# Will this change to a Trainium2 kernel pass its check?

The kernel runs 3 model parts in a row (bitnet, griffin, tinyllama) on the 8 cores of one Trainium2 chip. It is written with Tile and Bass and kept as a source tree under src/, which a build step joins into one file. The check builds it, runs it in the instruction-level simulator with the race detector on, and compares the outputs with a reference. The source before the change passes.

## The change

~~~diff
--- a/src/common/stream.py
+++ b/src/common/stream.py
@@ -1,6 +1,6 @@
 from concourse import bass
 from src.common.lines import Line, section
-RING = 8
+RING, DEPTH = 8, 4
 SHARE = 16384
 THIN = 4096
 def near_far(f, t, src, view, cols=slice(None), out=slice(None)):
@@ -17,7 +17,7 @@
         self.turn = 0
         self.fine = False
     def issue(self, s, loads, after=None, engine=None, share=SHARE):
-        landed = []
+        landed, flight = [], []
         engine = engine or self.f.nc.sync
         if after and loads:
             engine.wait_ge(after[0].sem, after[1])
@@ -27,7 +27,9 @@
             if line.at:
                 engine.wait_ge(line.sem, line.at)
             for out, src in (piece for part in parts for piece in self.pieces(*part, share)):
-                line.up(engine.dma_start(out=out, in_=src), 16)
+                if self.fine and len(flight) == DEPTH:
+                    engine.wait_ge(*flight.pop(0))
+                flight.append((line.sem, line.up(engine.dma_start(out=out, in_=src), 16)))
             s.finish(line, line.at, tensor)
             landed.append((line, line.at))
         return landed
--- a/src/schedule.py
+++ b/src/schedule.py
@@ -34,7 +34,7 @@
     f.vectors = f.place("vector", vectors.PLAN)
     with f.tc.manual_schedule(engines=ORDERED):
         bitnet(f, m, b, w, g, gw, e)
-        returned = griffin(f, b, g, gw, e, t, tw)
+        returned = griffin(f, b, g, gw, e, t, tw, griffin_loads.hidden(f, gw))
         tinyllama(f, e, t, tw, *returned)
 def bitnet(f, m, b, w, g, gw, e):
     hidden, lower = bitnet_loads.gate_weights(f, w), bitnet_loads.down_weights(f, w)
@@ -83,6 +83,7 @@
         wire.hops(pieces, STAGGERED)
         prepare.run(f, g)
         warm.wait(f, "hid", 8)
+        f.stream.load("behind_hid", griffin_loads.hidden(f, gw)[:2], behind=[b.remG])
         down.run(f, b, w, g)
         halves(wire, (g.xG0, g.xG1), (g.z0, g.z1), "s0 s1 r0 r1 h0 h1 q0 q1", rows=((g.stats0, g.row0), (g.stats1, g.row1)))
         down.run_rest(f, b, w)
@@ -101,21 +102,20 @@
     pieces = [Piece(landing, source[:]) for landing, source in zip(landings, sources)]
     pieces += [Piece(landing, row[:1, :], place=lambda t, r: t[r % 4 : r % 4 + 1]) for landing, row in rows]
     wire.hops(pieces, [("shrq".index(step[0]) % 2 + 1, int(step[1]) + 2 * (step[0] in "rq")) for step in order.split()], **home)
-def griffin(f, b, g, w, e, t, tw):
+def griffin(f, b, g, w, e, t, tw, hidden):
     k, _ = tiny_loads.past(f, e)
-    hidden = griffin_loads.hidden(f, w)
     with gather(f, spreads=[g.uG0, g.uG1]) as wire:
-        f.stream.load("behind_x0", griffin_loads.out(f, w) + hidden[:1], behind=g.xG1, share=THIN)
+        f.stream.load("behind_x0", griffin_loads.out(f, w) + hidden[2:3], behind=g.xG1)
         branches.run(f, g, w)
         halves(wire, (g.uG0, g.uG1), (g.u0, g.u1), "s0 h0 s1 h1")
         warm.wait(f, "u", 8, bank=1)
     with gather(f, spreads=[g.mG0, g.mG1, g.zG0, g.zG1, g.stats0, g.stats1], hops=2) as wire:
-        f.stream.load("behind_u", hidden[1:3], behind=g.uG1, share=THIN)
+        f.stream.load("behind_u", hidden[3:] + griffin_loads.down(f, w)[:1], behind=g.uG1)
         gates.run(f, g, w)
         halves(wire, (g.mG0, g.mG1), (g.m0, g.m1), "s0 h0 s1 h1")
         f.ids.read(f.nc.scalar)
         warm.wait(f, "m", 12)
-        f.stream.load("behind_m", hidden[3:], behind=g.mG1, share=THIN)
+        f.stream.load("behind_m", griffin_loads.down(f, w)[1:], behind=g.mG1, share=THIN)
         griffin_mix_out.run(f, g, w, b.y, 0)
         griffin_mix_out.run(f, g, w, b.y, 1)
         halves(wire, (g.zG0, g.zG1), (g.zz0, g.zz1), "s0 h0 s1 h1 r0 r1 q0 q1", rows=((g.stats0, g.row0), (g.stats1, g.row1)))
@@ -123,13 +123,13 @@
     own, last = f.place("griffin_back", griffin_back.PLAN), griffin_back.landing(f)
     hidG = (g.hidG10, g.hidG11, g.hidG00, g.hidG01)
     with gather(f, spreads=[*hidG, t.xG, e.stats], hops=2) as wire:
-        f.stream.load("behind_z1", [k] + griffin_loads.down(f, w) + tiny_loads.queries(f, tw)[:1], behind=g.zG1[:1])
+        f.stream.load("behind_z1", [k] + tiny_loads.queries(f, tw), behind=g.zG1[:1])
         griffin_gate_up.run(f, g, w)
         pieces = [Piece(landing, hid[:]) for landing, hid in zip(hidG, (g.hid10, g.hid11, g.hid00, g.hid01))]
         wire.hops(pieces, ((1, 0), (1, 1), (2, 0), (2, 1), (1, 2), (2, 2), (1, 3), (2, 3)))
         tiny_prepare.rotation(f, t)
         tiny_prepare.turn_keys(f, e, (0, 1, 2, 3), (1, 2, 3, 0))
-        late = tiny_loads.keys_values(f, tw) + tiny_loads.queries(f, tw)[1:] + tiny_loads.past(f, e)[1:]
+        late = tiny_loads.keys_values(f, tw) + tiny_loads.past(f, e)[1:]
         f.stream.load("behind_hid2", late, behind=[g.hidG11[0]])
         griffin_down.second(f, g, w, e)
         exchange(wire, (t.xG,), (e.z,), row=(e.stats, e.row))
~~~

## Review

The diff changes Stream.issue in src/common/stream.py so that flights are throttled at DEPTH 4 when self.fine is true. From that hunk: what do issue, load, pieces and fine do in the whole file?

~~~text
$ cat -n src/common/stream.py | sed -n '1,75p'
1	from concourse import bass
2	from src.common.lines import Line, section
3	RING = 8
4	SHARE = 16384
5	THIN = 4096
6	def near_far(f, t, src, view, cols=slice(None), out=slice(None)):
7	    half, parts = src.shape[0] // 2, []
8	    for other in (False, True):
9	        rows = src[bass.ds(f.ids.die(f.nc.sync, other) * half, half), cols]
10	        n = t.shape[1] // 2
11	        parts.append((t[:, n * other : n * (other + 1), out], view(rows)))
12	    return (t, parts)
13	class Stream:
14	    def __init__(self, f):
15	        self.f = f
16	        self.ring = [Line(f.tc, f"load{i}") for i in range(RING)]
17	        self.turn = 0
18	        self.fine = False
19	    def issue(self, s, loads, after=None, engine=None, share=SHARE):
20	        landed = []
21	        engine = engine or self.f.nc.sync
22	        if after and loads:
23	            engine.wait_ge(after[0].sem, after[1])
24	        for tensor, parts in loads:
25	            line = self.ring[self.turn % RING]
26	            self.turn += 1
27	            if line.at:
28	                engine.wait_ge(line.sem, line.at)
29	            for out, src in (piece for part in parts for piece in self.pieces(*part, share)):
30	                line.up(engine.dma_start(out=out, in_=src), 16)
31	            s.finish(line, line.at, tensor)
32	            landed.append((line, line.at))
33	        return landed
34	    def pieces(self, out, src, share):
35	        if not self.fine or len(out.shape) != 3 or out.shape[0] < 64:
36	            return [(out, src)]
37	        rows = out.shape[1]
38	        count = min(rows, max(1, round(rows * (out.shape[0] // 16 * out.shape[2] * 2) / share)))
39	        spans = [slice(rows * k // count, rows * (k + 1) // count) for k in range(count)]
40	        return [(out[:, span], src[:, span]) for span in spans]
41	    def load(self, name, loads, engine=None, behind=(), share=SHARE):
42	        with section(self.f, name) as s:
43	            if behind:
44	                sp = self.f.nc.sync
45	                sp.keepalive_nop([sp.lower_ap(t[:]) for t in behind])
46	            self.issue(s, loads, engine=engine, share=share)
47	            if behind:
48	                s.finish(self.ring[(self.turn - 1) % RING], self.ring[(self.turn - 1) % RING].at, *behind)
~~~

The lines show that every piece of one load adds 16 to one Line semaphore (line 30), and before the change the later wait was on the total only (lines 28, 31). The new wait takes an intermediate count while later pieces of the same Line may be in flight. Following Line from the import in line 2: where are Line and up defined, and where is fine used in src/?

~~~text
$ grep -rnE 'class Line|def section|def up|\.fine\b|stream\.issue|stream\.load|Line\(' src
src/schedule.py:41:    f.stream.load("bitnet_tokens", bitnet_loads.tokens(f, m), engine=f.nc.scalar)
src/schedule.py:42:    f.stream.load("bitnet_first", [vectors.first_load(f)])
src/schedule.py:45:    f.stream.load("bitnet_tables", bitnet_loads.tables(f, m), engine=f.nc.scalar)
src/schedule.py:50:    f.stream.load("bitnet_heads", bitnet_loads.heads(f, w))
src/schedule.py:53:    f.stream.fine = True
src/schedule.py:76:    f.stream.load("behind_z", lower + griffin_loads.branches(f, gw), behind=b.zG2[:1])
src/schedule.py:80:        f.stream.load("behind_gate", griffin_loads.gate_r(f, gw) + griffin_loads.gate_i(f, gw), share=THIN)
src/schedule.py:108:        f.stream.load("behind_x0", griffin_loads.out(f, w) + hidden[:1], behind=g.xG1, share=THIN)
src/schedule.py:113:        f.stream.load("behind_u", hidden[1:3], behind=g.uG1, share=THIN)
src/schedule.py:118:        f.stream.load("behind_m", hidden[3:], behind=g.mG1, share=THIN)
src/schedule.py:126:        f.stream.load("behind_z1", [k] + griffin_loads.down(f, w) + tiny_loads.queries(f, tw)[:1], behind=g.zG1[:1])
src/schedule.py:133:        f.stream.load("behind_hid2", late, behind=[g.hidG11[0]])
src/schedule.py:148:    f.stream.load("behind_x3", tiny_loads.out(f, w), behind=t.xG)
src/common/lines.py:2:class Line:
src/common/lines.py:5:    def up(self, inst, by=1):
src/common/lines.py:15:def section(f, name):
src/common/frame.py:11:        self.pe, self.act, self.dve, self.pool = (Line(tc, n) for n in ("pe", "act", "dve", "pool"))
src/common/stream.py:16:        self.ring = [Line(f.tc, f"load{i}") for i in range(RING)]
src/common/stream.py:18:        self.fine = False
src/common/stream.py:35:        if not self.fine or len(out.shape) != 3 or out.shape[0] < 64:
src/bitnet/attend.py:80:        f.stream.issue(s, rides)
~~~

The grep showed Line at src/common/lines.py:2, section at line 15, and fine set to True at src/schedule.py:53, ahead of the loads from line 76 on. Following those results: what does up return, and how is the count kept?

~~~text
$ cat -n src/common/lines.py | sed -n '1,60p'
1	from contextlib import contextmanager
2	class Line:
3	    def __init__(self, tc, name):
4	        self.sem, self.at = tc.alloc_semaphore(name), 0
5	    def up(self, inst, by=1):
6	        inst.then_inc(self.sem, by)
7	        self.at += by
8	        return self.at
9	class Section:
10	    def __init__(self):
11	        self.done = {}
12	    def finish(self, line, value, *tensors):
13	        self.done.setdefault((line.sem, value), []).extend(t[:] for t in tensors)
14	@contextmanager
15	def section(f, name):
16	    lines = f.engines + f.stream.ring
17	    for line in lines:
18	        line.at = 0
19	    s = Section()
20	    with f.tc.tile_critical(name=name, done=s.done):
21	        yield s
22	        for line in lines:
23	            if line.at:
24	                s.done.setdefault((line.sem, line.at), [])
~~~

The grep placed fine = True at src/schedule.py:53 and stream.load calls at lines 41 to 148. From the schedule.py hunks: in which order and gather sections do bitnet's loads lie around line 83, where behind_hid is added with remG?

~~~text
$ cat -n src/schedule.py | sed -n '28,104p'
28	SPECS = {**BITNET_SPEC, **GRIFFIN_SPEC, **TINYLLAMA_SPEC}
29	STAGGERED = ((1, 0), (1, 1), (2, 0), (1, 2), (2, 1), (1, 3), (2, 2), (2, 3))
30	def run(f):
31	    m, b, w = f.place("front", FRONT), f.place("back", BACK), f.place("bitnet_w", WEIGHTS)
32	    g, gw = f.place("griffin", GRIFFIN), f.place("griffin_w", GRIFFIN_WEIGHTS)
33	    e, t, tw = f.place("early", EARLY), f.place("late", LATE), f.place("tinyllama_w", TINYLLAMA_WEIGHTS)
34	    f.vectors = f.place("vector", vectors.PLAN)
35	    with f.tc.manual_schedule(engines=ORDERED):
36	        bitnet(f, m, b, w, g, gw, e)
37	        returned = griffin(f, b, g, gw, e, t, tw)
38	        tinyllama(f, e, t, tw, *returned)
39	def bitnet(f, m, b, w, g, gw, e):
40	    hidden, lower = bitnet_loads.gate_weights(f, w), bitnet_loads.down_weights(f, w)
41	    f.stream.load("bitnet_tokens", bitnet_loads.tokens(f, m), engine=f.nc.scalar)
42	    f.stream.load("bitnet_first", [vectors.first_load(f)])
43	    f.ids.read(f.nc.sync)
44	    tables.load_alone(f, tables.LOGS)
45	    f.stream.load("bitnet_tables", bitnet_loads.tables(f, m), engine=f.nc.scalar)
46	    consts.make(f)
47	    tiny_prepare.mask(f, e)
48	    lift.clear(f, m)
49	    f.ids.read(f.nc.vector)
50	    f.stream.load("bitnet_heads", bitnet_loads.heads(f, w))
51	    vectors.turn(f, True)
52	    lift.run(f, m, w)
53	    f.stream.fine = True
54	    mixed, mine = (m.mixG0, m.mixG1, m.mixG2, m.mixG3), (m.mix0, m.mix1, m.mix2, m.mix3)
55	    with gather(f, spreads=[(t, t) for t in mixed] + [b.zG0, b.zG1, b.zG2, b.stats], hops=3, spares=[m.spare[:]]) as wire:
56	        large = bitnet_loads.out_weights(f, w) + hidden[:1]
57	        small = bitnet_loads.own_columns(f, m) + vectors.rest_loads(f, 3)
58	        attend.first(f, m, w, [load for pair in zip(large, small) for load in pair] + hidden[1:])
59	        attend.step(f, m, w, 0)
60	        attend.step(f, m, w, 1)
61	        exchange_heads(f, wire, m, mixed, mine, (0, 1))
62	        down.clear_repeats(f, w)
63	        attend.step(f, m, w, 2)
64	        attend.last_softmax(f, m)
65	        f.ids.read(f.nc.tensor)
66	        mix_out.early(f, m, w, 0)
67	        attend.last_values(f, m)
68	        mix_out.early(f, m, w, 1)
69	        exchange_heads(f, wire, m, mixed, mine, (2, 3))
70	        lift.turn_own(f, m)
71	        vectors.turn(f, False)
72	        prepare.taps(f, g)
73	        mix_out.early(f, m, w, 2)
74	        mix_out.last(f, m, b, w)
75	        exchange(wire, (b.zG0, b.zG1, b.zG2), (b.z0, b.z1, b.z2), row=(b.stats, b.row))
76	    f.stream.load("behind_z", lower + griffin_loads.branches(f, gw), behind=b.zG2[:1])
77	    warm.wait(f, "z", 10)
78	    with gather(f, spreads=[b.hidG0, b.hidG1, b.hidG2, (b.remG, b.remG), g.xG0, g.xG1, g.stats0, g.stats1], hops=2) as wire:
79	        gate_up.run(f, b, w)
80	        f.stream.load("behind_gate", griffin_loads.gate_r(f, gw) + griffin_loads.gate_i(f, gw), share=THIN)
81	        pieces = [Piece(landing, hid[:]) for landing, hid in ((b.hidG0, b.hid0), (b.hidG1, b.hid1), (b.hidG2, b.hid2))]
82	        pieces.append(Piece((b.remG, b.remG), b.rem[:64, :], place=lambda t, r: t[64 * (r % 2) : 64 * (r % 2) + 64, r // 2]))
83	        wire.hops(pieces, STAGGERED)
84	        prepare.run(f, g)
85	        warm.wait(f, "hid", 8)
86	        down.run(f, b, w, g)
87	        halves(wire, (g.xG0, g.xG1), (g.z0, g.z1), "s0 s1 r0 r1 h0 h1 q0 q1", rows=((g.stats0, g.row0), (g.stats1, g.row1)))
88	        down.run_rest(f, b, w)
89	def exchange_heads(f, wire, m, landings, mixes, heads):
90	    pieces = []
91	    for h in heads:
92	        spare = (f.consts.zero[:16, :8], m.spare[:, h])
93	        pieces.append(Piece((landings[h], landings[h]), mixes[h][:], place=lambda t, r: t[:, r], senders=GROUPS, spare=spare))
94	    wire.hops(pieces, ((1, 0), (2, 0), (1, 1), (2, 1)))
95	def exchange(wire, landings, sources, row=None, **home):
96	    pieces = [Piece(landing, source[:]) for landing, source in zip(landings, sources)]
97	    if row:
98	        pieces.append(Piece(row[0], row[1][:1, :], place=lambda t, r: t[r % 4 : r % 4 + 1]))
99	    wire.hops(pieces, [(hop, i) for hop in (1, 2) for i in range(len(pieces))], **home)
100	def halves(wire, landings, sources, order, rows=(), **home):
101	    pieces = [Piece(landing, source[:]) for landing, source in zip(landings, sources)]
102	    pieces += [Piece(landing, row[:1, :], place=lambda t, r: t[r % 4 : r % 4 + 1]) for landing, row in rows]
103	    wire.hops(pieces, [("shrq".index(step[0]) % 2 + 1, int(step[1]) + 2 * (step[0] in "rq")) for step in order.split()], **home)
104	def griffin(f, b, g, w, e, t, tw):
~~~

Line.up returns the running count, so one Line counts several pieces, and lines 17-18 of src/common/lines.py zero at per section. Hazards: intermediate counts on a shared Line, bitnet weights sharing bytes with the tiles of behind_hid, two evaluations of hidden, and queue order on sync. From griffin_loads in the diff: how are its loads defined?

~~~text
$ grep -rnE '^def |near_far|^[A-Z_]+ = |hidden|down' src/griffin/loads.py
1:from src.common.stream import near_far
2:def piece(f, t, name, j, count):
3:    return near_far(f, t, f.ins[name], lambda rows: rows.rearrange("(r j p) c -> j p r c", j=count, p=128)[j])
4:def pieces(f, tensors, name):
6:def narrow_pieces(f, tensors, name):
12:            parts += near_far(f, t, f.ins[name], view, slice(at, at + 256), slice(at, at + 256))[1]
15:def branches(f, w):
18:def gate_r(f, w):
20:def gate_i(f, w):
22:def out(f, w):
24:def hidden(f, w):
27:def down(f, w):
28:    return pieces(f, (w.wmd0, w.wmd1, w.wmd2, w.wmd3), "griffin_w_mdown")
~~~

The grep showed that hidden is at src/griffin/loads.py:24 and that down, at line 27, takes placed tiles such as w.wmd0; the definition of GRIFFIN_WEIGHTS lies elsewhere. The bytes decide the early behind_hid load. Following f.place from src/schedule.py:31-34: where do the Griffin hidden and down weights and remG lie?

~~~text
$ grep -rnE 'def hidden|w\.wm[a-z]+[0-9]|"?wm[a-z]*|GRIFFIN_WEIGHTS|WEIGHTS = |wd[0-9]|def place|remG' src
src/griffin/down.py:12:    weights = ((w.wmd0, w.wmd1), (w.wmd2, w.wmd3))
src/griffin/plan.py:40:WEIGHTS = {
src/griffin/plan.py:46:    "wmg": ("front", 0, 2, 512),
src/griffin/plan.py:47:    "wmu": ("front", 16384, 2, 512),
src/griffin/plan.py:48:    "wmd": ("side", 0, 4, 256),
src/griffin/plan.py:50:WEIGHTS = {f"{n}{j}": (zone, at + 16 * cols * j, [128, 8, cols]) for n, (zone, at, count, cols) in WEIGHTS.items() for j in range(count)}
src/griffin/loads.py:24:def hidden(f, w):
src/griffin/loads.py:25:    g, u = narrow_pieces(f, (w.wmg0, w.wmg1), "griffin_w_mgate"), narrow_pieces(f, (w.wmu0, w.wmu1), "griffin_w_mup")
src/griffin/loads.py:28:    return pieces(f, (w.wmd0, w.wmd1, w.wmd2, w.wmd3), "griffin_w_mdown")
src/griffin/hand_back.py:7:def place(rows, h, r):
src/griffin/gate_up.py:22:        s.finish(f.pe, ready, w.wmg0, w.wmu0, w.wmg1, w.wmu1)
src/griffin/gate_up.py:26:    for i, weights in enumerate(((w.wmg0, w.wmg1), (w.wmu0, w.wmu1))):
src/schedule.py:18:from src.griffin.plan import WEIGHTS as GRIFFIN_WEIGHTS
src/schedule.py:32:    g, gw = f.place("griffin", GRIFFIN), f.place("griffin_w", GRIFFIN_WEIGHTS)
src/schedule.py:78:    with gather(f, spreads=[b.hidG0, b.hidG1, b.hidG2, (b.remG, b.remG), g.xG0, g.xG1, g.stats0, g.stats1], hops=2) as wire:
src/schedule.py:82:        pieces.append(Piece((b.remG, b.remG), b.rem[:64, :], place=lambda t, r: t[64 * (r % 2) : 64 * (r % 2) + 64, r // 2]))
src/common/arena.py:29:    def place(self, name, zone, at, shape, dtype=BF16):
src/common/arena.py:35:    def place_all(self, prefix, table):
src/common/frame.py:16:    def place(self, prefix, table):
src/tinyllama/plan.py:35:WEIGHTS = {
src/build.py:181:    def place(name):
src/bitnet/down.py:11:        s.finish(f.pool, f.pool.up(f.nc.gpsimd.memset(w.wd2[:REPEATS], 0.0)), w.wd2)
src/bitnet/down.py:14:    t, landed = (w.wd0, w.wd1, w.wd2, w.wd3)[piece], (b.hidG0, b.hidG1, b.hidG2, (b.remG, b.remG))[piece][far]
src/bitnet/down.py:38:        s.finish(f.pe, f.pe.at, w.wd0, w.wd1, w.wd2, w.wd3, *b.hidG0, *b.hidG1, *b.hidG2, b.remG, f.banks[1])
src/bitnet/down.py:43:        s.finish(f.pe, ready, w.wd0, w.wd1, w.wd2, w.wd3, b.hidG0[1], b.hidG1[1], *b.hidG2, b.remG)
src/bitnet/plan.py:46:    "remG": ("wide", 15360, [128, 4, 320]),
src/bitnet/plan.py:54:WEIGHTS = {
src/bitnet/plan.py:63:    "wd3": ("tail", 18432, [128, 4, 384]),
src/bitnet/loads.py:52:    for j, t in enumerate((w.wd0, w.wd1, w.wd2)):
src/bitnet/loads.py:59:        parts += [(w.wd3[rows, :, out], src[:, cols].rearrange("(s o q) c -> o q s c", o=2, q=SHARE)[odd][REST_AT:]) for cols, out in own]
src/bitnet/loads.py:60:    return loads + [(w.wd3, parts)]
~~~

The grep put wmg and wmu in zone front from offset 0, 16384 upward, wmd in zone side from 0 (src/griffin/plan.py:46-48), and remG in zone wide. Bytes decide whether the early loads hit live tiles. Following those zone names: which tiles of every plan lie in front and side?

~~~text
$ grep -rnE '\("(front|side)", |"front"|"side"|ZONES|front=|side=' src
src/griffin/plan.py:46:    "wmg": ("front", 0, 2, 512),
src/griffin/plan.py:47:    "wmu": ("front", 16384, 2, 512),
src/griffin/plan.py:48:    "wmd": ("side", 0, 4, 256),
src/schedule.py:31:    m, b, w = f.place("front", FRONT), f.place("back", BACK), f.place("bitnet_w", WEIGHTS)
src/common/arena.py:7:    "front": 32768,
src/common/arena.py:10:    "side": 16384,
src/tinyllama/plan.py:11:    "x": ("front", 14176, [64, 256]),
src/tinyllama/plan.py:15:    "mixG": ("front", 1536, [128, 4, 8, 24]),
src/tinyllama/plan.py:16:    "yG": ("front", 3072, [64, 8, 256]),
src/tinyllama/plan.py:17:    "rbc": ("front", 7168, [128, 24], F32),
src/tinyllama/plan.py:18:    "qn": ("front", 7264, [128, 4, 24]),
src/tinyllama/plan.py:19:    "kvn": ("front", 7456, [128, 24]),
src/tinyllama/plan.py:20:    "q": ("front", 7520, [128, 6, 96]),
src/tinyllama/plan.py:21:    "k2": ("front", 8672, [128, 24]),
src/tinyllama/plan.py:22:    "v2": ("front", 8736, [24, 2, 64]),
src/tinyllama/plan.py:23:    "p0": ("front", 8992, [128, 664]),
src/tinyllama/plan.py:24:    "p1": ("front", 10336, [128, 664]),
src/tinyllama/plan.py:25:    "pT": ("front", 11680, [128, 5, 192]),
src/tinyllama/plan.py:26:    "pTn": ("front", 13600, [24, 192]),
src/tinyllama/plan.py:27:    "mix": ("front", 13984, [128, 4, 24]),
src/tinyllama/plan.py:28:    "y": ("front", 14688, [64, 256]),
src/tinyllama/plan.py:29:    "part": ("front", 15200, [128, 8], F32),
src/tinyllama/plan.py:30:    "peak": ("front", 15232, [128, 2], F32),
src/tinyllama/plan.py:31:    "total": ("front", 15264, [128, 2], F32),
src/tinyllama/plan.py:32:    "inv": ("front", 15296, [128, 2], F32),
src/tinyllama/plan.py:33:    "rot": ("front", 15360, [128, 128]),
src/tinyllama/plan.py:39:    "wo": ("front", 24576, [128, 16, 256]),
src/bitnet/plan.py:55:    "wkv0": ("front", 0, [128, 10, 256]),
src/bitnet/plan.py:56:    "wkv1": ("front", 5120, [128, 10, 256]),
src/bitnet/plan.py:66:    WEIGHTS[f"wq{_i}"] = ("front", 10240 + 5120 * _i, [128, 10, 256])
src/bitnet/plan.py:67:    WEIGHTS[f"wo{_i}"] = ("side", 3840 * _i, [128, 5, 384])
~~~

The lists showed front and side held BitNet wkv, wq and wo before wmg, wmu and wmd, and that front also has TinyLlama entries such as x, q and rot. The shared-Line count weighs more now. Following line.up and wait_ge in src/common/stream.py: what do the pages say of several DMAs adding to one semaphore and of waits on a partial count?

~~~text
$ grep -rnE 'semaphore.*(race|partial|intermediate|out of order|order)|(race|partial|out of order|unordered).*semaphore|DMA.*(out of order|any order|complete in)' docs
(library or docs, not printed)
~~~

The grep pointed to docs/trainium-docs/engines/05-dma-engines.md:147, which says that the engines serving one DMA, 16 at most, finish independently of each other, and that each engine taking part adds one to the semaphore after its own data. A printed race rule is still missing. Following that result: which library lines define how the detector judges a wait that several unordered increments can meet?

~~~text
$ grep -rnE '[Ss]emaphore ?[Rr]ace|SemaphoreRace|race.*(wait_ge|increment|semaphore)|(wait|semaphore).*(ambiguous|racy|race)' lib/concourse
(library or docs, not printed)
~~~

The grep pointed to lib/concourse/race_detector.pyi:42, where SemaphoreRace is a class of its own; no line yet said which wait raises it. Following that result: do the stub's surrounding comments state the rule for a wait on a count that several DMAs of one semaphore in flight can meet?

~~~text
$ cat -n lib/concourse/race_detector.pyi | sed -n '1,80p'
(library or docs, not printed)
~~~

The stub names SemaphoreRace but gives no rule for it, so that question is unanswered there. The earlier grep pointed to docs/trainium-docs/engines/05-dma-engines.md:131 and 147 on queue order and counts. Does that page say whether two DMAs of one queue may add to one semaphore ahead of a wait on the first count?

~~~text
$ cat -n docs/trainium-docs/engines/05-dma-engines.md | sed -n '125,180p'
(library or docs, not printed)
~~~

Lines 147-152 of that page settle it: two DMAs in flight on one semaphore can mix, so count 16 may pass before the first lands. A further hazard is the move of tiny_loads.queries(f, tw)[1:] to behind_z1, ahead of griffin_gate_up. From src/schedule.py:126: where do the TinyLlama query weights lie, and which printed Griffin tiles share their bytes?

~~~text
$ grep -rnE '"w[a-z0-9]+": \(|"(hidG|zG|mG|uG|xG|zz|hid|x|m|u)[0-9]*": \(|^    "[a-z_]+": [0-9]+,|def queries|return .*w\.wq|for .*"(hidG|zG|hid|mG|xG|uG)' src
src/griffin/plan.py:41:    "wu": ("last", 0, 2, 256),
src/griffin/plan.py:42:    "wy": ("last", 8192, 2, 256),
src/griffin/plan.py:43:    "wr": ("stem", 19968, 2, 256),
src/griffin/plan.py:44:    "wi": ("stem", 0, 2, 256),
src/griffin/plan.py:45:    "wo": ("stem", 8192, 2, 256),
src/griffin/plan.py:46:    "wmg": ("front", 0, 2, 512),
src/griffin/plan.py:47:    "wmu": ("front", 16384, 2, 512),
src/griffin/plan.py:48:    "wmd": ("side", 0, 4, 256),
src/common/arena.py:5:    "fix": 6144,
src/common/arena.py:6:    "stem": 28160,
src/common/arena.py:7:    "front": 32768,
src/common/arena.py:8:    "work": 14336,
src/common/arena.py:9:    "wide": 21120,
src/common/arena.py:10:    "side": 16384,
src/common/arena.py:11:    "pair": 16384,
src/common/arena.py:12:    "deep": 34816,
src/common/arena.py:13:    "tail": 21504,
src/common/arena.py:14:    "last": 21184,
src/tinyllama/plan.py:11:    "x": ("front", 14176, [64, 256]),
src/tinyllama/plan.py:36:    "wq0": ("last", 0, [128, 8, 512]),
src/tinyllama/plan.py:37:    "wq1": ("last", 8192, [128, 8, 512]),
src/tinyllama/plan.py:38:    "wkv": ("deep", 30720, [128, 16, 128]),
src/tinyllama/plan.py:39:    "wo": ("front", 24576, [128, 16, 256]),
src/tinyllama/loads.py:12:def queries(f, w):
src/bitnet/plan.py:3:    "x0": ("stem", 0, [128, 2560]),
src/bitnet/plan.py:4:    "x1": ("stem", 5120, [128, 2560]),
src/bitnet/plan.py:5:    "x2": ("stem", 10240, [128, 2560]),
src/bitnet/plan.py:32:    "x1": ("work", 0, [128, 800], F32),
src/bitnet/plan.py:55:    "wkv0": ("front", 0, [128, 10, 256]),
src/bitnet/plan.py:56:    "wkv1": ("front", 5120, [128, 10, 256]),
src/bitnet/plan.py:57:    "wg0": ("deep", 0, [128, 8, 496]),
src/bitnet/plan.py:58:    "wu0": ("deep", 7936, [128, 8, 368]),
src/bitnet/plan.py:59:    "wg1": ("deep", 13824, [128, 8, 496]),
src/bitnet/plan.py:60:    "wu1": ("deep", 21760, [128, 8, 368]),
src/bitnet/plan.py:61:    "wg2": ("deep", 27648, [128, 4, 496]),
src/bitnet/plan.py:62:    "wu2": ("deep", 31616, [128, 4, 368]),
src/bitnet/plan.py:63:    "wd3": ("tail", 18432, [128, 4, 384]),
~~~

The last lines put wq1 at 8192 in zone last, where wy also starts; the other tiles of that zone were not all listed, so the byte hazard of behind_z1 stays partly open. The shared-Line count likely fires on lines already read. What does the check report for the changed kernel?

## Verdict

1. The change moves loads earlier and, when fine is True (src/schedule.py:53), makes issue wait on the entry four pieces back.
2. Before, stream.py:25-32 gave each load one ring Line and named only its final count in finish; line 28 waits only for the final count of a Line's previous load. Mixed pieces could not satisfy a total.
3. Now each piece records line.up's running count (lines.py:5-8). near_far (stream.py:6-12) gives two parts per call, and line 34 may split them further, so 16 is waited on while another piece of the same Line is in flight. The DMA page, lines 147-152, says that engines finish independently and a later DMA's increments can fill an earlier count. Different increments can meet this wait. The detector has a SemaphoreRace class; its rule was not read.
4. Bytes: wmg and wmu in front, wmd in side, lie over BitNet wkv, wq and wo; wq1 starts at wy's offset in last. The last readers of these were not opened, so an overwrite stays open, likely ordered by Tile.
5. Order: behind_hid holds sync for remG, whose hops are traced earlier (schedule.py:83). The engine of the hops was not read, so a blocked queue stays open, weighed lower.
6. The partial count weighs most and likely fires as a semaphore race.

Forecast: semaphore race.

## The check

~~~text
tile_stack_bitnet_griffin_tinyllama.py: 44 modules, 1829 lines
E   concourse.bass_interp.WorkerRaceCondition: Worker process crashed during simulation: 1 (exit code 1), 2 (exit code 1), 3 (exit code 1), 4 (exit code 1), 5 (exit code 1), 6 (exit code 1), 7 (exit code 1), 8 (exit code 1)
E   Worker 1 raised bass_rust.SemaphoreRace: SP (I-41219) waits for semaphore $108 load3 >= 32, which can be met by SP (I-621) (incremented it to 32) and also by SP (I-622) (incremented it to 48): on hardware the wait may pass after either.
E   (The other workers' errors are in this exception's `raised`, and on stderr.)
1 failed
~~~

## Finding the cause

The check failed with a SemaphoreRace on load3: the wait for 32 can be met by the increment to 32 or by the one to 48. The message names instructions, not lines. From that output: does check.log name the source lines of the wait and the increments, and any other error on the other workers?

~~~text
$ grep -rnE 'SemaphoreRace|stream\.py|schedule\.py|attend\.py|load[0-9]|[Dd]eadlock|conflicting' check.log
29:bass_rust.SemaphoreRace: SP (I-41219) waits for semaphore $108 load3 >= 32, which can be met by SP (I-621) (incremented it to 32) and also by SP (I-622) (incremented it to 48): on hardware the wait may pass after either.
43:bass_rust.SemaphoreRace: SP (I-41219) waits for semaphore $108 load3 >= 32, which can be met by SP (I-621) (incremented it to 32) and also by SP (I-622) (incremented it to 48): on hardware the wait may pass after either.
57:bass_rust.SemaphoreRace: SP (I-41219) waits for semaphore $108 load3 >= 32, which can be met by SP (I-621) (incremented it to 32) and also by SP (I-622) (incremented it to 48): on hardware the wait may pass after either.
71:bass_rust.SemaphoreRace: SP (I-41219) waits for semaphore $108 load3 >= 32, which can be met by SP (I-621) (incremented it to 32) and also by SP (I-622) (incremented it to 48): on hardware the wait may pass after either.
85:bass_rust.SemaphoreRace: SP (I-41219) waits for semaphore $108 load3 >= 32, which can be met by SP (I-621) (incremented it to 32) and also by SP (I-622) (incremented it to 48): on hardware the wait may pass after either.
99:bass_rust.SemaphoreRace: SP (I-41219) waits for semaphore $108 load3 >= 32, which can be met by SP (I-621) (incremented it to 32) and also by SP (I-622) (incremented it to 48): on hardware the wait may pass after either.
113:bass_rust.SemaphoreRace: SP (I-41219) waits for semaphore $108 load3 >= 32, which can be met by SP (I-621) (incremented it to 32) and also by SP (I-622) (incremented it to 48): on hardware the wait may pass after either.
127:bass_rust.SemaphoreRace: SP (I-41219) waits for semaphore $108 load3 >= 32, which can be met by SP (I-621) (incremented it to 32) and also by SP (I-622) (incremented it to 48): on hardware the wait may pass after either.
142:E   Worker 1 raised bass_rust.SemaphoreRace: SP (I-41219) waits for semaphore $108 load3 >= 32, which can be met by SP (I-621) (incremented it to 32) and also by SP (I-622) (incremented it to 48): on hardware the wait may pass after either.
~~~

src/bitnet/attend.py:80 calls stream.issue directly with the loads of src/schedule.py:58, after fine is set at line 53. From that line: which section and engine surround the issue?

~~~text
$ cat -n src/bitnet/attend.py | sed -n '60,100p'
60	    n = f.act.up(nc.scalar.activation(out=inv[:], in_=sums[:, :320], func=ACT.Ln))
61	    s.finish(f.act, n, sums)
62	    nc.scalar.wait_ge(f.act.sem, n)
63	    n = f.act.up(nc.scalar.activation(out=inv[:], in_=inv[:], func=ACT.Exp, scale=-1.0))
64	    nc.vector.wait_ge(f.act.sem, n)
65	    nc.vector.wait_ge(f.pe.sem, ready[1])
66	    n = f.dve.up(nc.vector.tensor_tensor(out=out[:], in0=mixed[:, :320], in1=inv[:], op=OP.mult))
67	    s.finish(f.dve, n, out, inv, mixed)
68	def bufs(m, head):
69	    return ((m.swap0, m.t10, m.t20, m.q0), (m.swap1, m.t11, m.t21, m.q1))[head % 2]
70	def soften(f, m, s, head, scored):
71	    p, peak = ((m.p0, m.peak0), (m.p1, m.peak1))[head % 2]
72	    groups = [(n, at_pe, [(r, p[:n, at : at + r.shape[1]])]) for r, at, (_, n), at_pe in zip(score_rows(f, head), SPANS, TILES, scored)]
73	    ready = peaks(f, s, groups, peak, banks=BANKS)
74	    return exps(f, s, groups, ready, peak, None, [p, *f.banks[2 * (head % 2) : 2 * (head % 2) + 2]])
75	def first(f, m, w, rides):
76	    with section(f, "bitnet_attend_first") as s:
77	        made = turn_tables(f, m, s)
78	        rotate(f, m, s, f.banks[3], *bufs(m, 1)[:3], m.k, tables=made, scale=SCALE)
79	        ready = project(f, m, w, s, 0)
80	        f.stream.issue(s, rides)
81	        values(f, m, s)
82	        rotate(f, m, s, f.banks[4], *bufs(m, 0), ready=ready)
83	def step(f, m, w, i):
84	    with section(f, f"bitnet_attend{i}") as s:
85	        scored = score(f, m, s, i)
86	        ready = project(f, m, w, s, i + 1)
87	        soft = soften(f, m, s, i, scored)
88	        rotate(f, m, s, f.banks[4 + (i + 1) % 2], *bufs(m, i + 1), ready=ready)
89	        mix(f, m, s, i, turn(f, m, s, i, soft))
90	def last_softmax(f, m):
91	    with section(f, "bitnet_attend3") as s:
92	        soften(f, m, s, 3, score(f, m, s, 3))
93	def last_values(f, m):
94	    with section(f, "bitnet_attend_mix3") as s:
95	        mix(f, m, s, 3, turn(f, m, s, 3))
~~~

The verdict left open which tiles lie in zone last beside wq0, wq1, wu and wy. From the plan lines printed for TinyLlama and Griffin: which entries of every plan lie in last, and which share bytes with wq1?

~~~text
$ grep -rnE '"last", ' src
src/griffin/plan.py:12:        **landing(f"stats{_h}", "last", 16384 + 1024 * _h, [4, 128], F32),
src/griffin/plan.py:13:        f"row{_h}": ("last", 18432 + 512 * _h, [1, 128], F32),
src/griffin/plan.py:41:    "wu": ("last", 0, 2, 256),
src/griffin/plan.py:42:    "wy": ("last", 8192, 2, 256),
src/tinyllama/plan.py:4:    "row": ("last", 19648, [1, 48], F32),
src/tinyllama/plan.py:7:    "sq": ("last", 19456, [128, 2, 48]),
src/tinyllama/plan.py:36:    "wq0": ("last", 0, [128, 8, 512]),
src/tinyllama/plan.py:37:    "wq1": ("last", 8192, [128, 8, 512]),
src/bitnet/plan.py:16:    "spare": ("last", 20224, [16, 4, 8, 8]),
src/bitnet/plan.py:41:    **landing("stats", "last", 16384, [4, 480], F32),
~~~

The grep of check.log showed one SemaphoreRace text and no source line; attend.py:75-82 showed issue on sync in one section; the zone list showed no entry at 8192 to 16384 but wy and wq1. Does waiting for all pieces issued on the oldest Line remove the ambiguous count?

The message says that SP waits for load3 >= 32, and that the increments by I-621 to 32 and by I-622 to 48 can both meet it. In the changed issue, src/common/stream.py stores (line.sem, line.up(...)) for every piece, and engine.wait_ge(*flight.pop(0)) waits for that stored count. Line.up at src/common/lines.py:5-8 returns a running count, so an earlier piece of a load that has several pieces yields a partial count. By the message, the wait asks for 32 on the semaphore, I-621 brings it to 32 and I-622 to 48, so the wait may pass after either. The added append, which stores that count, and the added wait for it set this off; the old code waited for a load's total.

~~~diff
--- a/src/common/stream.py
+++ b/src/common/stream.py
@@ -28,8 +28,11 @@
                 engine.wait_ge(line.sem, line.at)
             for out, src in (piece for part in parts for piece in self.pieces(*part, share)):
                 if self.fine and len(flight) == DEPTH:
-                    engine.wait_ge(*flight.pop(0))
-                flight.append((line.sem, line.up(engine.dma_start(out=out, in_=src), 16)))
+                    oldest = flight[0]
+                    engine.wait_ge(oldest.sem, oldest.at)
+                    flight = [other for other in flight if other is not oldest]
+                line.up(engine.dma_start(out=out, in_=src), 16)
+                flight.append(line)
             s.finish(line, line.at, tensor)
             landed.append((line, line.at))
         return landed
~~~

The SemaphoreRace on load3 should vanish, because each throttle wait now asks for every increment issued so far on the oldest Line, and at most four pieces stay in flight within one load. The moved loads will likely pass as well, though the queue order of behind_hid has not been read.

~~~text
tile_stack_bitnet_griffin_tinyllama.py: 44 modules, 1832 lines
Relative error of output 0 in the simulator: 6.042e-03
Relative error of output 1 in the simulator: 7.666e-03
Relative error of output 2 in the simulator: 7.685e-03
1 passed
~~~

## Why

In src/common/stream.py, every piece of a load adds 16 to the semaphore of one Line. The change stored the running count after each piece and, with fine set and four entries listed, had issue wait for the oldest stored count, although a later piece of that Line could already be issued. The check raised SemaphoreRace: SP's wait for load3 >= 32 could be met by I-621 (to 32) and also by I-622 (to 48). The patch altered only this wait and its list, asking for the oldest Line's current count; the moved loads stayed and the check passed, which bears out the mechanism.

In these runs, a wait in issue for an earlier count failed with a later piece of that Line already issued, while waits for the count of all its pieces issued by then held.

Read before the verdict: src/common/stream.py:1-75, src/common/lines.py:1-60, src/schedule.py:28-104, lib/concourse/race_detector.pyi:1-80, docs/trainium-docs/engines/05-dma-engines.md:125-180.
